# Will this change to a Trainium2 kernel pass its check?

The kernel runs 3 model parts in a row (fnetl, yuan, dsdec) on the 8 cores of one Trainium2 chip. It is written with Tile and Bass and kept as a source tree under src/, which a build step joins into one file. The check builds it, runs it in the instruction-level simulator with the race detector on, and compares the outputs with a reference. The source before the change passes.

## The change

~~~diff
--- a/src/common/places.py
+++ b/src/common/places.py
@@ -1,31 +1,31 @@
 PLACES = {
-    "f_mixed": 0, "d_lat.2": 0, "d_mix": 0, "y_recvb": 0, "d_y": 0, "d_opart": 128, "f_cos_d.3": 2560, "d_yT": 4096,
-    "vec_raw": 6656, "f_cos_t": 6784, "d_ql": 8192, "d_ctx": 8192, "d_pdiag": 8576, "y_cos_rows": 8960,
-    "f_part0": 8960, "f_y": 8960, "y_mixa": 8960, "y_sta": 8960, "d_qn": 8960, "d_krrow": 8960, "d_qr": 9088,
-    "d_krT": 9088, "d_newT": 9152, "f_xT1": 9216, "y_stalla": 9216, "parts_in": 9472, "d_part": 9472, "y_tail": 9472,
-    "vec_rows": 9856, "y_cos_rest": 10368, "f_x.3": 10496, "y_twice": 10496, "y_hsend": 11008, "y_n": 11648,
-    "f_x.1": 12544, "y_rows": 13568, "y_rsend": 13696, "f_xT0": 14592, "d_turn": 15232, "d_rope_vec": 15488,
-    "y_wu.3": 15616, "d_x4": 15616, "d_h4": 17152, "d_hid": 17920, "f_w_up.1": 21120, "f_part1": 21120,
-    "y_wd.1": 21120, "f_n": 25216, "d_wuv": 25216, "y_partb": 25216, "f_hid": 26240, "f_x.0": 27264, "f_cen": 27264,
-    "y_mallb": 27264, "d_wo.1": 27264, "f_sin_d.3": 29312, "d_latT.1": 31360, "d_pT": 31360, "f_b_b": 33408,
-    "d_wu.3": 34688, "y_wq.1": 35456, "y_mixb": 35456, "y_h2a": 35456, "y_stb": 35456, "y_ptb": 36480, "y_pa": 36480,
-    "y_sqb": 37248, "y_pta": 38528, "y_sqa": 38528, "f_recv1": 39552, "d_qrecv": 39552, "d_krraw": 40128,
-    "y_xallb": 40192, "d_pall": 40192, "d_rope_rows": 44800, "f_turned": 45056, "f_res": 46656, "y_sin_rest": 48064,
-    "y_wu.0": 48384, "d_new": 53888, "d_wd.3": 53888, "f_sin_t": 54912, "y_res": 54912, "d_h": 54912, "d_p": 54912,
-    "d_qsend": 56192, "d_rope": 56768, "d_qrp": 57024, "d_pnew": 57216, "d_which": 57408, "y_rot": 57472,
-    "y_mask": 57728, "y_wu.2": 57984, "f_cos_d.1": 63488, "y_stallb": 63488, "y_wd.4": 64512, "f_sin_d.2": 67584,
-    "d_lat.0": 68608, "d_wd.0": 68608, "f_cos_d.0": 71680, "d_wd.1": 72704, "f_g_b": 76800, "y_xalla": 76800,
-    "onesf": 78848, "y_wv.1": 79360, "y_xb": 79360, "d_sq": 80384, "d_gc": 81152, "y_xa": 82176, "d_x": 82432,
-    "ones": 83456, "y_wv.0": 83712, "y_hid": 83712, "d_wd.4": 87552, "f_sin_d.1": 87808, "d_lat.1": 87808,
-    "d_wd.5": 91648, "f_x.4": 91904, "f_x.2": 93952, "y_sin_rows": 96000, "d_ctxall": 96000, "y_wg.0": 96384,
-    "f_all1": 101888, "y_q": 101888, "d_latT.0": 101888, "d_wu.0": 101888, "y_v": 103168, "y_k": 104704,
-    "f_all0": 107008, "d_wd.2": 107392, "y_malla": 110080, "d_latT.2": 110080, "d_wu.2": 111488, "y_hall": 112128,
-    "f_cos_d.2": 117248, "y_cos": 117248, "d_rotn": 118272, "d_wg.2": 118272, "y_wk.1": 121344, "d_wkv": 121344,
-    "d_rotT": 123776, "d_wu.1": 123776, "y_wo.0": 125440, "f_w_up.0": 129536, "y_wd.2": 129920, "y_wu.1": 134016,
-    "y_resin": 139520, "d_wq.1": 139520, "d_wg.0": 139520, "y_wk.0": 140800, "y_sin": 144896, "f_w_down.0": 145536,
-    "y_wd.3": 145664, "y_wg.1": 149760, "ident": 155264, "y_wg.3": 155520, "f_w_down.1": 161024, "y_wd.5": 161024,
-    "vec": 165120, "power": 165312, "vec_blocks": 165376, "y_wg.2": 165568, "y_wo.1": 171072, "d_wo.0": 171072,
-    "f_sin_d.0": 175168, "y_wd.0": 175168, "f_recv0": 179264, "y_h": 179264, "d_wukT": 179264, "d_wg.1": 179264,
-    "d_wq.0": 181312, "y_wq.0": 184512, "d_wg.3": 184768, "f_own": 188608, "d_wuk": 188608,
+    "d_rope": 0, "d_pdiag": 0, "d_mix": 0, "d_h4": 0, "d_part": 0, "y_rot": 256, "d_gc": 256, "vec_raw": 512,
+    "y_cos": 512, "d_x4": 768, "d_rope_vec": 1152, "y_wg.3": 1280, "d_hid": 2304, "y_tail": 2304, "d_y": 2304,
+    "y_rows": 6400, "d_yT": 6400, "f_all0": 6784, "y_hsend": 6784, "y_sta": 6784, "d_sq": 6784, "y_mixa": 7040,
+    "y_sqa": 7296, "d_wuv": 7552, "y_rsend": 9600, "y_wd.3": 9600, "f_cen": 10880, "f_w_up.1": 11904, "y_q": 13696,
+    "y_hid": 13696, "f_y": 14976, "f_sin_d.2": 16000, "f_hid": 16000, "y_res": 17536, "d_h": 17536, "d_wg.2": 17536,
+    "d_qn": 18304, "d_krraw": 18304, "d_krrow": 18368, "d_qr": 18432, "d_wuk": 18816, "y_pa": 18816, "y_stb": 19584,
+    "f_x.3": 20096, "y_pta": 20864, "d_wukT": 20864, "y_sin": 21120, "y_sin_rows": 22144, "d_rope_rows": 22400,
+    "y_mask": 22656, "y_cos_rest": 22912, "y_cos_rows": 23040, "y_xa": 23040, "y_wg.2": 23296, "ident": 28800,
+    "y_wu.1": 29056, "ones": 34560, "f_all1": 34816, "y_n": 34816, "y_mallb": 34816, "d_wo.1": 34816,
+    "y_partb": 34816, "f_part0": 36864, "d_wo.0": 38912, "f_x.4": 39936, "y_twice": 39936, "f_sin_t": 41984,
+    "d_lat.0": 43008, "f_cos_d.1": 43264, "d_wd.1": 44288, "f_mixed": 47360, "y_recvb": 48384, "f_cos_t": 49920,
+    "f_w_up.0": 51200, "y_xallb": 51200, "f_w_down.0": 55296, "d_pall": 57856, "y_wg.0": 59392, "f_cos_d.2": 64896,
+    "y_wd.0": 64896, "y_hall": 68992, "d_wq.1": 68992, "d_wg.0": 68992, "f_xT1": 74112, "d_newT": 74496,
+    "d_opart": 74496, "d_krT": 74560, "y_sin_rest": 74752, "d_turn": 74880, "d_qsend": 75136, "d_ctx": 75264,
+    "vec": 75712, "f_x.0": 75904, "y_stallb": 75904, "y_xb": 76928, "onesf": 77952, "f_w_down.1": 78464, "d_x": 78464,
+    "y_wd.2": 79232, "f_xT0": 82560, "power": 83328, "y_wk.0": 83392, "y_wd.4": 83392, "f_g_b": 87488,
+    "y_wd.1": 87488, "f_res": 89536, "vec_rows": 90944, "d_ctxall": 91584, "y_wu.2": 91968, "f_sin_d.3": 97472,
+    "f_part1": 97472, "parts_in": 97472, "f_x.1": 101568, "d_ql": 103616, "y_stalla": 104384, "y_wg.1": 104640,
+    "d_which": 110144, "y_wu.3": 110208, "y_wu.0": 115712, "f_cos_d.3": 121216, "d_lat.2": 121216, "d_wd.3": 121216,
+    "f_cos_d.0": 125312, "d_wd.0": 125312, "d_pnew": 129408, "f_x.2": 129600, "y_xalla": 129600, "y_wv.1": 131648,
+    "y_ptb": 131648, "y_h2a": 131648, "y_sqb": 131648, "d_rotT": 131648, "d_wu.1": 131648, "y_mixb": 133696,
+    "f_own": 135744, "y_v": 135744, "vec_blocks": 137792, "y_wq.1": 137984, "y_wd.5": 137984, "y_wo.1": 142080,
+    "d_latT.2": 142080, "d_wu.2": 142080, "y_wq.0": 146176, "d_pT": 147584, "d_wd.2": 147584, "d_qrp": 150272,
+    "d_new": 150464, "f_sin_d.1": 151488, "d_lat.1": 151488, "d_wd.5": 151680, "f_n": 155584, "f_sin_d.0": 157632,
+    "d_rotn": 159680, "d_wg.1": 159680, "f_recv1": 162752, "y_h": 162752, "d_wkv": 162752, "d_latT.1": 165184,
+    "d_wu.0": 165184, "y_wo.0": 168000, "d_wu.3": 170688, "f_recv0": 172096, "y_k": 172096, "d_latT.0": 173376,
+    "d_wd.4": 176192, "y_wk.1": 177344, "y_resin": 181440, "d_wq.0": 181568, "d_wg.3": 181568, "y_wv.0": 182720,
+    "f_turned": 186816, "d_qrecv": 187712, "y_malla": 188288, "d_p": 188288, "f_b_b": 188416,
 }
 
--- a/src/common/stream.py
+++ b/src/common/stream.py
@@ -9,10 +9,17 @@
         self.ring = [tc.alloc_semaphore(f"stream_{i}") for i in range(RING)]
     def add(self, name, src, dst=None, clear=None):
         self.queue.append(Load(name, src, dst, clear))
+    def mark(self, name):
+        self.queue.append(name)
     def advance(self, stage):
-        now = -1 if stage is None else self.arena.plan.stages[stage]
-        while self.queue and self.arena.plan.free_after(self.queue[0].name) <= now:
+        self.now = -1 if stage is None else self.arena.plan.stages[stage]
+        while self.queue and not isinstance(self.queue[0], str) and self.arena.plan.free_after(self.queue[0].name) <= self.now:
             self.issue(self.queue.pop(0))
+    def gate(self, name, ap, stage):
+        assert self.queue[0] == name, self.queue[0]
+        self.queue.pop(0)
+        self.nc.sync.keepalive_nop([self.nc.sync.lower_ap(ap)])
+        self.advance(stage)
     def issue(self, load):
         tile = self.arena[load.name]
         sem = self.ring[self.issued % RING]
--- a/src/dsdec/plan.py
+++ b/src/dsdec/plan.py
@@ -25,7 +25,7 @@
     p.add("d_wkv", (P, KT * KVC + P - KVC), "y_attn", "d_q")
     p.add("d_gc", (B, C), "y_attn", "d_kv")
     p.add("d_wo", (P, HEADS, D), "d_in", "d_mix", parts=2)
-    p.add("d_wg", (P, KT, HIDC), "d_kv", "d_gu", parts=4)
+    p.add("d_wg", (P, KT, HIDC), ("d_kv", "d_kv", "d_attn", "d_attn"), "d_gu", parts=4)
     p.add("d_wu", (P, KT, HIDC), "d_ctx", "d_gu", parts=4)
     p.add("d_wd", (P, 6, D), "d_mix", "d_down", parts=6)
     p.add("d_rope", (P, P), "start", "d_kv")
@@ -37,7 +37,7 @@
     p.add("d_h", (P, KT, T), "d_in", "d_kv")
     p.add("d_qn", (P, HEADS, T), "d_q", "d_q")
     p.add("d_qr", (P, T), "d_q", "d_q")
-    p.add("d_qsend", (P, 8, SEND), "start", "d_q")
+    p.add("d_qsend", (P, 8, SEND), "start", "d_attn")
     p.add("d_qrecv", (P, 8, SEND), "y_qkv", "d_attn")
     p.add("d_krrow", (B, ROT), "d_kv", "d_kv")
     p.add("d_newT", (P, CT, B), "d_kv", "d_attn")
@@ -51,14 +51,14 @@
     p.add("d_pdiag", (ROWS, ROWS), "d_ctx", "d_ctx")
     p.add("d_pnew", (P, ROWS), "start", "d_ctx")
     p.add("d_which", (ROWS, B), "start", "d_ctx")
-    p.add("d_ctx", (P, 8, CT * B, 2), "d_ctx", "d_ctx")
+    p.add("d_ctx", (P, 8, CT * B, 2), "d_ctx", "d_gu")
     p.add("d_ctxall", (P, 8, CT * B, 2), "y_qkv", "d_mix")
     p.add("d_mix", (P, HEADS, T), "d_mix", "d_mix")
-    p.add("d_opart", (P, KT, T), "d_mix", "d_mix")
+    p.add("d_opart", (P, KT, T), "d_mix", "d_down")
     p.add("d_x4", (P, KT, T), "d_gu", "d_out", F32)
     p.add("d_h4", (P, KT, T), "d_gu", "d_gu")
     p.add("d_hid", (P, 6, T), "d_gu", "d_down")
-    p.add("d_part", (P, KT, T), "d_down", "d_down")
+    p.add("d_part", (P, KT, T), "d_down", "d_out")
     p.add("d_pall", (P, 8, KT, T), "d_gu", "d_out")
     p.add("d_yT", (P, KT, T), "d_out", "d_out")
     p.add("d_y", (T, D), "d_out", "d_out")
--- a/src/fnetl/plan.py
+++ b/src/fnetl/plan.py
@@ -23,13 +23,13 @@
     p.add("f_n", (ROWS, D), "f_dft", "f_dft")
     p.add("f_res", (P, DT * ROWS + PAD), "start", "f_out")
     for c in range(CHUNKS):
-        p.add(f"f_xT{c}", (P, KC, ROWS), "f_dft", "f_up")
+        p.add(f"f_xT{c}", (P, KC, ROWS), "f_dft", "f_down")
         p.add(f"f_all{c}", (P, 8, KC, ROWS), "f_dft", "f_up")
-        p.add(f"f_part{c}", (P, 8, KC, ROWS), "f_down", "f_down")
+        p.add(f"f_part{c}", (P, 8, KC, ROWS), "f_down", "f_out")
         p.add(f"f_recv{c}", (P, 8 * KC * ROWS + PAD), "start", "f_out")
     p.add("f_hid", (P, HT, T), "f_up", "f_down")
     p.add("f_cen", (ROWS, D), "f_out", "f_out", F32)
-    p.add("f_y", (ROWS, D), "f_out", "f_out")
+    p.add("f_y", (ROWS, D), "f_out", "y_attn")
 def loads(s, ins):
     s.add("f_cos_t", ins["fnetl_cos_t"][:, :])
     s.add("f_sin_t", ins["fnetl_sin_t"][:, :])
@@ -38,13 +38,13 @@
         for name, key in (("f_cos_d", "fnetl_cos_d"), ("f_sin_d", "fnetl_sin_d")):
             s.add(f"{name}.{i}", ins[key].rearrange("(p k) d -> p k d", p=P)[:, 2 * i : 2 * i + 2, :])
     in_parts(s, ins, "f_w_up", "fnetl_w_m0up", DT, 2)
-    in_parts(s, ins, "f_w_down", "fnetl_w_m0down", HT, 2)
 def in_parts(s, ins, name, key, tiles, parts):
     src = ins[key].rearrange("(p k) n -> p k n", p=P)
     per = tiles // parts
     for i in range(parts):
         s.add(f"{name}.{i}", src[:, per * i : per * (i + 1), :])
-def rows(s, ins):
+def late_loads(s, ins):
+    in_parts(s, ins, "f_w_down", "fnetl_w_m0down", HT, 2)
     s.add("f_g_b", ins["fnetl_g_b0"].rearrange("(o d) -> o d", o=1).to_broadcast([ROWS, D]))
     s.add("f_b_b", ins["fnetl_b_b0"].rearrange("(o d) -> o d", o=1).to_broadcast([ROWS, D]))
 
--- a/src/schedule.py
+++ b/src/schedule.py
@@ -26,6 +26,11 @@
     dplan.buffers(p)
     p.place()
     return p
+def gated_waits(s, ex, first, mark, ap, stage):
+    def last():
+        ex.wait(first + CHUNKS - 1)
+        s.gate(mark, ap, stage)
+    return [lambda c=c: ex.wait(first + c) for c in range(CHUNKS - 1)] + [last]
 def fnetl(tc, a, s, pool, ins, y0):
     nc = tc.nc
     outs_of = [a[f"f_all{c}"][:] for c in range(CHUNKS)] + [fmlp.received(a, c) for c in range(CHUNKS)]
@@ -45,7 +50,7 @@
         tables.masks(tc, a)
         dtables.build(tc, a)
         tables.ropes(tc, a)
-        fmlp.up(tc, a, [lambda c=c: ex.wait(c) for c in range(CHUNKS)])
+        fmlp.up(tc, a, gated_waits(s, ex, 0, "x1", a[f"f_all{CHUNKS - 1}"][:], "f_dft"))
         s.advance("f_up")
         for c in range(CHUNKS):
             fmlp.down(tc, a, c)
@@ -54,7 +59,7 @@
         s.advance("f_down")
         for k in range(8):
             qkv.fold(tc, a, "y_wq", k)
-        ffinish.run(tc, a, pool, [lambda c=c: ex.wait(CHUNKS + c) for c in range(CHUNKS)])
+        ffinish.run(tc, a, pool, gated_waits(s, ex, CHUNKS, "parts", fmlp.received(a, CHUNKS - 1), "f_down"))
         enter.scaled(tc, a, pool)
         ex.send(4, a["y_hall"][:], a["y_hsend"][:], GATHER, "R p k t -> S p R k t")
         enter.residual(tc, a)
@@ -65,7 +70,7 @@
         ex.send(6, y0[:, :], a["f_y"][:], GATHER, "R p d -> S (R p) d")
         for i in (4, 5, 6):
             ex.wait(i)
-    s.advance("f_out")
+    s.gate("y0", a["y_hall"][:], "f_out")
 def mlp_pieces(tc, a, ex, pool):
     def project():
         ex.wait(2)
@@ -159,18 +164,26 @@
     s.advance("b_rows")
     ex.wait(2)
     output.final(tc, a, outs[2])
+def load_order(s, ins):
+    fplan.loads(s, ins)
+    s.mark("x1")
+    fplan.late_loads(s, ins)
+    yplan.loads(s, ins)
+    yplan.attention_weights(s, ins)
+    yplan.gate_weights(s, ins)
+    s.mark("parts")
+    yplan.up_weights(s, ins)
+    s.mark("y0")
+    yplan.down_weights(s, ins)
+    dplan.cache_loads(s, ins)
+    dplan.weights(s, ins)
 def program(tc, ins, outs):
     nc = tc.nc
     with tc.tile_pool(name="arena", bufs=1) as sbuf, tc.tile_pool(name="banks", bufs=8, space=bass.MemoryType.PSUM) as psum, tc.tile_pool(name="small", bufs=2) as small, tc.tile_pool(name="work", bufs=1) as work:
         pool = Scratch(small, work)
         a = Arena(tc, make_plan(), sbuf, psum)
         s = Stream(tc, a)
-        fplan.loads(s, ins)
-        fplan.rows(s, ins)
-        yplan.loads(s, ins)
-        yplan.weights(s, ins)
-        dplan.cache_loads(s, ins)
-        dplan.weights(s, ins)
+        load_order(s, ins)
         y0 = nc.dram_tensor("y0_all", [640, 1024], BF16)
         y1 = nc.dram_tensor("y1_all", [8, 128, 3, 256], BF16)[:, :, :, :]
         with tc.manual_schedule(engines=ENGINES):
--- a/src/yuan/plan.py
+++ b/src/yuan/plan.py
@@ -16,7 +16,7 @@
     p.add("y_wo", (P, KT, 256), "start", "y_down", parts=2)
     p.add("y_wg", (P, KT, HIDC), "start", "d_mix", parts=4)
     p.add("y_wu", (P, KT, HIDC), "start", "d_mix", parts=4)
-    p.add("y_wd", (P, 6, D), "f_out", "d_down", parts=6)
+    p.add("y_wd", (P, 6, D), ("y_qkv",) * 3 + ("y_attn",) * 3, "d_down", parts=6)
     for n in ("y_cos", "y_sin"):
         p.add(f"{n}_rows", (P, 2, 64), "start", "f_up")
         p.add(f"{n}_rest", (64, 64), "start", "f_up")
@@ -25,8 +25,8 @@
     p.add("y_rot", (P, P), "start", "y_qkv")
     p.add("y_mask", (P, P), "start", "y_o")
     p.add("y_n", (80, 1024), "f_out", "f_out")
-    p.add("y_hsend", (P, 8, TOK), "f_out", "f_out")
-    p.add("y_rsend", (P, 4, 2, 2, TOK), "f_out", "f_out")
+    p.add("y_hsend", (P, 8, TOK), "f_out", "y_qkv")
+    p.add("y_rsend", (P, 4, 2, 2, TOK), "f_out", "y_qkv")
     p.add("y_hall", (P, 8, 8, TOK), "f_dft", "y_qkv")
     p.add("y_resin", (P, 8, 2, TOK), "f_dft", "y_qkv")
     p.add("y_res", (P, 2, T), "y_qkv", "y_down")
@@ -36,13 +36,13 @@
     p.add("y_v", (P, 3, HEADS * P), "y_qkv", "y_o")
     p.add("y_pta", (P, 3, P), "y_attn", "y_attn")
     p.add("y_ptb", (P, HEADS, 2, 256), "y_attn", "y_o")
-    p.add("y_mixa", (P, HEADS, 64), "y_attn", "y_attn")
-    p.add("y_mixb", (P, HEADS, 256), "y_attn", "y_o")
+    p.add("y_mixa", (P, HEADS, 64), "y_attn", "y_gu")
+    p.add("y_mixb", (P, HEADS, 256), "y_attn", "y_down")
     for g, n in (("a", 64), ("b", 256)):
         stage = {"a": "y_o", "b": "y_down"}[g]
         p.add(f"y_x{g}", (P, 2, n), stage, "b_rows")
         p.add(f"y_sq{g}", (P, 2, n), stage, stage)
-        p.add(f"y_st{g}", (1, n), stage, stage, F32)
+        p.add(f"y_st{g}", (1, n), stage, {"a": "y_down", "b": "d_kv"}[g], F32)
     p.add("y_h2a", (P, 8, 2, 64), "y_gu", "y_gu")
     p.add("y_malla", (P, 8, HEADS, 64), "y_qkv", "y_down")
     p.add("y_mallb", (P, 8, HEADS, 256), "y_qkv", "y_down")
@@ -53,15 +53,15 @@
     p.add("parts_in", (P, 8, KT, NEXT), "y_qkv", "d_gu")
     p.add("y_recvb", (P, 8, 2, BULK), "d_gu", "b_rows")
     p.add("y_hid", (P, 6, T), "y_gu", "d_down")
-    p.add("y_pa", (P, KT, NEXT), "y_down", "y_down")
-    p.add("y_partb", (P, 8, 2, BULK), "d_gu", "b_rows")
+    p.add("y_pa", (P, KT, NEXT), "y_down", "d_q")
+    p.add("y_partb", (P, 8, 2, BULK), "d_gu", "d_out")
     p.add("y_rows", (P, 3, 256), "b_rows", "b_rows")
     p.add("y_tail", (NEXT, D), "b_rows", "b_rows")
 def loads(s, ins):
     for name, key in (("y_cos", "yuan_cos"), ("y_sin", "yuan_sin")):
         s.add(f"{name}_rows", ins[key][:256, :].rearrange("(t p) e -> p t e", p=P))
         s.add(f"{name}_rest", ins[key][256:, :])
-def weights(s, ins):
+def attention_weights(s, ins):
     for w in "qkv":
         src = ins[f"yuan_w_{w}"].rearrange("(h p k) n -> p h k n", h=2, p=P)
         for h in range(2):
@@ -69,7 +69,10 @@
     src = ins["yuan_w_o"].rearrange("(k p) n -> p k n", p=P)
     for h in range(2):
         s.add(f"y_wo.{h}", src[:, 8 * h : 8 * h + 8])
+def gate_weights(s, ins):
     by_block(s, ins, "y_wg", "yuan_w_gate", 2)
+def up_weights(s, ins):
     by_block(s, ins, "y_wu", "yuan_w_up", 2)
+def down_weights(s, ins):
     by_rows(s, ins, "y_wd", "yuan_w_down", 6)
 
~~~

## Review

Nothing has been printed yet beyond the change itself, which replaces the placement table, adds gates to the load stream and alters lifetimes. Which files make up src/, so that the stream, plan and exchange code can be opened?

~~~text
$ wc -l src/*
    1 src/NAME
  206 src/build.py
   72 src/common/arena.py
   16 src/common/base.py
   55 src/common/consts.py
   20 src/common/exchange.py
    6 src/common/gates.py
    5 src/common/halfturn.py
   32 src/common/norms.py
   10 src/common/ordering.py
    9 src/common/pe.py
   30 src/common/places.py
    9 src/common/rows.py
   26 src/common/softmax.py
   35 src/common/stream.py
   40 src/dsdec/attend.py
   26 src/dsdec/cache.py
   18 src/dsdec/config.py
   30 src/dsdec/newkey.py
   17 src/dsdec/normed.py
   45 src/dsdec/output.py
   79 src/dsdec/plan.py
   37 src/dsdec/query.py
   22 src/dsdec/tables.py
   12 src/fnetl/config.py
   53 src/fnetl/dft.py
   26 src/fnetl/finish.py
   27 src/fnetl/mlp.py
   49 src/fnetl/plan.py
    8 src/main.py
  195 src/schedule.py
   57 src/yuan/attend.py
   15 src/yuan/config.py
   24 src/yuan/enter.py
   26 src/yuan/finish.py
   50 src/yuan/mlp.py
   14 src/yuan/oproj.py
   74 src/yuan/plan.py
   46 src/yuan/qkv.py
   20 src/yuan/tables.py
 1542 total
~~~

The list shows 40 files of 1542 lines in all, with src/common/arena.py at 72 lines holding the arena. How does the arena turn names, stages and PLACES into addresses, and does it assert that live tiles do not overlap?

~~~text
$ cat -n src/common/arena.py | sed -n '1,72p'
1	from src.common.base import BF16, F32, P
2	from src.common.places import PLACES
3	SBUF_BYTES = 188 * 1024
4	BANK_BYTES = 2048
5	BANKS = 8
6	def size_of(dtype):
7	    return 4 if dtype == F32 else 2
8	class Buffer:
9	    def __init__(self, name, shape, dtype, first, last):
10	        self.name, self.shape, self.dtype, self.first, self.last, self.at = name, list(shape), dtype, first, last, None
11	        n = size_of(dtype)
12	        for s in self.shape[1:]:
13	            n *= s
14	        self.bytes = (n + 63) // 64 * 64
15	    def meets(self, other):
16	        return self.first <= other.last and other.first <= self.last
17	class Plan:
18	    def __init__(self, stages):
19	        self.stages = {s: i for i, s in enumerate(stages)}
20	        self.buffers, self.parts = {}, {}
21	    def add(self, name, shape, first, last, dtype=BF16, parts=1):
22	        assert name not in self.parts, name
23	        self.parts[name] = parts
24	        shape = list(shape)
25	        if parts > 1:
26	            assert shape[1] % parts == 0
27	            shape[1] //= parts
28	        for i in range(parts):
29	            one = f"{name}.{i}" if parts > 1 else name
30	            born = first[i] if isinstance(first, tuple) else first
31	            self.buffers[one] = Buffer(one, shape, dtype, self.stages[born], self.stages[last])
32	    def place(self):
33	        buffers = list(self.buffers.values())
34	        assert PLACES.keys() == self.buffers.keys(), sorted(PLACES.keys() ^ self.buffers.keys())
35	        for b in buffers:
36	            b.at = PLACES[b.name]
37	            assert b.at + b.bytes <= SBUF_BYTES, f"{b.name} ends at {b.at + b.bytes}"
38	        for i, b in enumerate(buffers):
39	            for o in buffers[:i]:
40	                assert not (b.meets(o) and b.at < o.at + o.bytes and o.at < b.at + b.bytes), f"{b.name} and {o.name} collide"
41	    def free_after(self, name):
42	        b = self.buffers[name]
43	        older = [o.last for o in self.buffers.values() if o is not b and o.at < b.at + b.bytes and b.at < o.at + o.bytes and o.last < b.first]
44	        return max(older, default=-1)
45	class Arena:
46	    def __init__(self, tc, plan, sbuf, psum):
47	        self.tc, self.plan, self.sbuf, self.psum, self.tiles = tc, plan, sbuf, psum, {}
48	    def __getitem__(self, name):
49	        if name not in self.tiles:
50	            b = self.plan.buffers[name]
51	            self.tiles[name] = self.sbuf.tile(b.shape, b.dtype, name=name, offset=b.at)
52	        return self.tiles[name]
53	    def at(self, name, k):
54	        parts = self.plan.parts[name]
55	        if parts == 1:
56	            return self[name][:, k]
57	        per = self.plan.buffers[f"{name}.0"].shape[1]
58	        return self[f"{name}.{k // per}"][:, k % per]
59	    def bank(self, shape, dtype=F32, name="bank"):
60	        n = 1
61	        for s in shape[1:]:
62	            n *= s
63	        assert n * size_of(dtype) <= BANK_BYTES and shape[0] <= P
64	        return self.psum.tile(list(shape), dtype, name=name, tag="bank")
65	class Scratch:
66	    def __init__(self, small, work):
67	        self.small, self.work = small, work
68	    def tile(self, shape, dtype, name):
69	        n = size_of(dtype)
70	        for s in shape[1:]:
71	            n *= s
72	        return (self.work if n > 1024 else self.small).tile(shape, dtype, name=name)
~~~

The same list shows src/schedule.py at 195 lines, where the change inserts its gates. In what order do the stages, sends, waits and stream advances run before the change?

~~~text
$ cat -n src/schedule.py | sed -n '1,80p'
1	from concourse import bass
2	from src.common import consts
3	from src.common.arena import Arena, Plan, Scratch
4	from src.common.base import BF16, ENGINES
5	from src.common.exchange import exchange
6	from src.common.ordering import Filler
7	from src.common.softmax import normalized
8	from src.common.stream import Stream
9	from src.dsdec import attend as dattend, cache, newkey, output, query, tables as dtables
10	from src.dsdec import plan as dplan
11	from src.dsdec.config import ROWS, SCALE
12	from src.fnetl import dft, finish as ffinish, mlp as fmlp
13	from src.fnetl import plan as fplan
14	from src.fnetl.config import CHUNKS
15	from src.yuan import attend, enter, finish as yfinish, mlp as ymlp, oproj, qkv, tables
16	from src.yuan import plan as yplan
17	from src.yuan.mlp import SLOTS
18	STAGES = ("start", "f_dft", "f_up", "f_down", "f_out", "y_qkv", "y_attn", "y_o", "y_gu", "y_down",
19	          "d_in", "d_q", "d_kv", "d_attn", "d_ctx", "d_mix", "d_gu", "d_down", "b_rows", "d_out", "end")
20	GATHER, TO_EACH = "repeat", "rearrange"
21	def make_plan():
22	    p = Plan(STAGES)
23	    consts.plan(p, "start", "end")
24	    fplan.buffers(p)
25	    yplan.buffers(p)
26	    dplan.buffers(p)
27	    p.place()
28	    return p
29	def fnetl(tc, a, s, pool, ins, y0):
30	    nc = tc.nc
31	    outs_of = [a[f"f_all{c}"][:] for c in range(CHUNKS)] + [fmlp.received(a, c) for c in range(CHUNKS)]
32	    outs_of += [a["y_hall"][:], a["y_resin"][:], y0[:, :]]
33	    with exchange(tc, outs_of, len(outs_of)) as ex:
34	        dft.turn_tables(nc, a)
35	        dft.mix_positions(nc, a)
36	        halves = dft.mix_features(nc, a)
37	        consts.widen(tc, a)
38	        dft.norm(nc, a, pool, halves)
39	        for c in range(CHUNKS):
40	            dft.turn_norm(nc, a, c)
41	            ex.send(c, a[f"f_all{c}"][:], a[f"f_xT{c}"][:], GATHER, "R p k t -> S p R k t")
42	        dft.residual(nc, a)
43	        s.advance("f_dft")
44	        consts.turn_blocks(tc, a)
45	        tables.masks(tc, a)
46	        dtables.build(tc, a)
47	        tables.ropes(tc, a)
48	        fmlp.up(tc, a, [lambda c=c: ex.wait(c) for c in range(CHUNKS)])
49	        s.advance("f_up")
50	        for c in range(CHUNKS):
51	            fmlp.down(tc, a, c)
52	            flat = a[f"f_part{c}"][:].rearrange("p s k t -> p s (k t)")
53	            ex.send(CHUNKS + c, fmlp.received(a, c), flat, TO_EACH, "R p S x -> S p R x")
54	        s.advance("f_down")
55	        for k in range(8):
56	            qkv.fold(tc, a, "y_wq", k)
57	        ffinish.run(tc, a, pool, [lambda c=c: ex.wait(CHUNKS + c) for c in range(CHUNKS)])
58	        enter.scaled(tc, a, pool)
59	        ex.send(4, a["y_hall"][:], a["y_hsend"][:], GATHER, "R p k t -> S p R k t")
60	        enter.residual(tc, a)
61	        ex.send(5, a["y_resin"][:].rearrange("p r m t -> p r (m t)"), a["y_rsend"][:].rearrange("p s d m t -> p (s d) (m t)"), TO_EACH, "R p S x -> S p R x")
62	        for w in "kv":
63	            for k in range(8):
64	                qkv.fold(tc, a, f"y_w{w}", k)
65	        ex.send(6, y0[:, :], a["f_y"][:], GATHER, "R p d -> S (R p) d")
66	        for i in (4, 5, 6):
67	            ex.wait(i)
68	    s.advance("f_out")
69	def mlp_pieces(tc, a, ex, pool):
70	    def project():
71	        ex.wait(2)
72	        oproj.run(tc, a, "b")
73	        ex.send(3, a["y_xallb"][:], a["y_xb"][:], GATHER, "R p m t -> S p R m t")
74	        ex.send(4, a["y_stallb"][:], a["y_stb"][:], GATHER, "R p t -> S (R p) t")
75	    def scale():
76	        ex.wait(3)
77	        ex.wait(4)
78	        ymlp.scale_input(tc, a, pool, "b")
79	    mlp = [project, scale] + [lambda j=j: ymlp.gate_up_b(tc, a, pool, j) for j in range(6)]
80	    return Filler(mlp + [lambda r=r, m=m: ymlp.down_b(tc, a, r, m) for r, m in SLOTS])
~~~

Arena lines 38 to 40 assert that no two tiles live in common stages overlap, and free_after takes the latest older overlapping stage; schedule lines 29 to 68 give the fnetl order. How does the stream issue a load, with which queue, semaphore and wait?

~~~text
$ cat -n src/common/stream.py | sed -n '1,35p'
1	from src.common.base import P
2	RING = 10
3	class Load:
4	    def __init__(self, name, src, dst, clear):
5	        self.name, self.src, self.dst, self.clear = name, src, dst, clear
6	class Stream:
7	    def __init__(self, tc, arena):
8	        self.tc, self.nc, self.arena, self.queue, self.issued = tc, tc.nc, arena, [], 0
9	        self.ring = [tc.alloc_semaphore(f"stream_{i}") for i in range(RING)]
10	    def add(self, name, src, dst=None, clear=None):
11	        self.queue.append(Load(name, src, dst, clear))
12	    def advance(self, stage):
13	        now = -1 if stage is None else self.arena.plan.stages[stage]
14	        while self.queue and self.arena.plan.free_after(self.queue[0].name) <= now:
15	            self.issue(self.queue.pop(0))
16	    def issue(self, load):
17	        tile = self.arena[load.name]
18	        sem = self.ring[self.issued % RING]
19	        self.issued += 1
20	        if load.clear:
21	            self.nc.gpsimd.memset(load.clear(tile), 0.0)
22	        with self.tc.tile_critical(name=f"load_{self.issued}", done={(sem, 16): [tile]}):
23	            self.nc.sync.dma_start(out=load.dst(tile) if load.dst else tile[:], in_=load.src).then_inc(sem, 16)
24	def by_block(s, ins, name, key, step):
25	    w = ins[key].rearrange("(b p m) n -> p b m n", p=P, m=2)
26	    for i in range(8 // step):
27	        view = lambda t: t[:].rearrange("p (b m) n -> p b m n", m=2)
28	        s.add(name if step == 8 else f"{name}.{i}", w[:, i * step : (i + 1) * step], view)
29	def by_rows(s, ins, name, key, tiles):
30	    w = ins[key]
31	    rows = w.shape[0]
32	    for i in range(tiles):
33	        n = min(P, rows - P * i)
34	        clear = (lambda t, n=n: t[: P - n, :, :]) if n < P else None
35	        s.add(f"{name}.{i}", w[P * i : P * i + n, :], lambda t, n=n: t[P - n :, 0, :], clear)
~~~

stream.py lines 12 to 23 issue loads on nc.sync in queue order. The end of schedule.py has not been shown. How does the program create the stream, the drams and the manual schedule?

~~~text
$ cat -n src/schedule.py | sed -n '159,195p'
159	    s.advance("b_rows")
160	    ex.wait(2)
161	    output.final(tc, a, outs[2])
162	def program(tc, ins, outs):
163	    nc = tc.nc
164	    with tc.tile_pool(name="arena", bufs=1) as sbuf, tc.tile_pool(name="banks", bufs=8, space=bass.MemoryType.PSUM) as psum, tc.tile_pool(name="small", bufs=2) as small, tc.tile_pool(name="work", bufs=1) as work:
165	        pool = Scratch(small, work)
166	        a = Arena(tc, make_plan(), sbuf, psum)
167	        s = Stream(tc, a)
168	        fplan.loads(s, ins)
169	        fplan.rows(s, ins)
170	        yplan.loads(s, ins)
171	        yplan.weights(s, ins)
172	        dplan.cache_loads(s, ins)
173	        dplan.weights(s, ins)
174	        y0 = nc.dram_tensor("y0_all", [640, 1024], BF16)
175	        y1 = nc.dram_tensor("y1_all", [8, 128, 3, 256], BF16)[:, :, :, :]
176	        with tc.manual_schedule(engines=ENGINES):
177	            consts.build(tc, a)
178	            me = nc.gpsimd.partition_id()
179	            nc.gpsimd.dma_start(out=a["f_own"][:], in_=ins["fnetl_x"][bass.ds(me * 80, 80), :])
180	            consts.load(tc, a, ins)
181	            dtables.load(nc, nc.gpsimd, a, ins)
182	            ffinish.pads(nc, a)
183	            s.advance(None)
184	            s.advance("start")
185	            fnetl(tc, a, s, pool, ins, y0)
186	        windows = [a[n][:] for n in ("y_malla", "y_xalla", "y_mallb", "y_xallb", "y_stallb", "y_stalla", "parts_in", "d_qrecv", "d_ctxall")]
187	        with exchange(tc, windows, 10) as ex, tc.manual_schedule(engines=ENGINES):
188	            qkv.run(tc, a, pool)
189	            s.advance("y_qkv")
190	            cached, mlp = Filler(cache.pieces(tc, a)), mlp_pieces(tc, a, ex, pool)
191	            last_tokens(tc, a, s, ex, pool, cached, mlp)
192	            nc.sync.dma_start(out=outs[0][:, :], in_=y0[:, :])
193	            dsdec(tc, a, s, ex, pool, cached, mlp)
194	        with exchange(tc, [a["y_recvb"][:], y1.rearrange("r p t c -> r p (t c)"), a["d_pall"][:]], 3) as ex, tc.manual_schedule(engines=ENGINES):
195	            ends(tc, a, s, ex, pool, mlp, y1, outs)
~~~

The change moves yplan.loads behind the mark x1, passed inside fmlp.up, while schedule line 47 runs tables.ropes earlier. Which tiles does src/yuan/tables.py read there?

~~~text
$ cat -n src/yuan/tables.py | sed -n '1,20p'
1	from src.common.base import ALU, BF16, P
2	from src.common.halfturn import half_turn
3	from src.common.pe import flip
4	from src.yuan.config import MASKED, TILES
5	def masks(tc, a):
6	    nc = tc.nc
7	    half_turn(nc, a["y_rot"][:], 64)
8	    nc.gpsimd.memset(a["y_mask"][:], 0.0)
9	    nc.gpsimd.affine_select(out=a["y_mask"][:], in_=a["y_mask"][:], pattern=[[-1, P]], base=0, channel_multiplier=1, compare_op=ALU.is_ge, fill=MASKED)
10	def ropes(tc, a):
11	    nc = tc.nc
12	    for out in ("y_cos", "y_sin"):
13	        twice = a["y_twice"]
14	        for half in range(2):
15	            nc.gpsimd.tensor_copy(twice[:, :2, half, :], a[f"{out}_rows"][:])
16	            nc.gpsimd.tensor_copy(twice[:64, 2, half, :], a[f"{out}_rest"][:])
17	        bank = a.bank((P, 320), BF16)
18	        for t, (lo, n) in enumerate(TILES):
19	            flip(nc, bank[:, lo : lo + n], twice[:n, t, :, :].rearrange("p h e -> p (h e)"), a["ident"][:n, :n])
20	        nc.vector.tensor_copy(a[out][:], bank[:])
~~~

The yuan tables at lines 15 and 16 read rows and rest tiles, filled by yplan.loads. Schedule line 48 hands the waits to fmlp.up, and the change puts a gate in the last of them. Where in src/fnetl/mlp.py are those waits called, and what else does the code there read or emit?

~~~text
$ cat -n src/fnetl/mlp.py | sed -n '1,27p'
1	from src.common.base import ACT, P
2	from src.common.consts import column
3	from src.common.pe import chain
4	from src.fnetl.config import CHUNKS, DT, HALF, HT, KC, ROWS
5	def up(tc, a, waits):
6	    nc = tc.nc
7	    banks = [[a.bank((P, 4, ROWS)) for _ in range(2)] for _ in range(HT)]
8	    for c in range(CHUNKS):
9	        waits[c]()
10	        for m in range(HT):
11	            for h in range(2):
12	                pairs = [(a.at("f_w_up", KC * c + j)[:, m::HT], a[f"f_all{c}"][:, 4 * h : 4 * h + 4, j, :]) for j in range(KC)]
13	                chain(nc, banks[m][h][:], pairs, first=c == 0, last=c == CHUNKS - 1)
14	    for m in range(HT):
15	        for h in range(2):
16	            out = a["f_hid"][:, m, h * HALF : (h + 1) * HALF].rearrange("p (r t) -> p r t", r=4)
17	            nc.scalar.activation(out, banks[m][h][:], ACT.Gelu_apprx_tanh, bias=column(a, "fnetl_b_m0up", m))
18	def down(tc, a, c):
19	    nc = tc.nc
20	    for j in range(KC):
21	        for h in range(2):
22	            bank = a.bank((P, 4, ROWS))
23	            cols = slice(h * HALF, (h + 1) * HALF)
24	            chain(nc, bank[:], ((a.at("f_w_down", m)[:, KC * c + j :: DT], a["f_hid"][:, m, cols]) for m in range(HT)))
25	            (nc.vector.tensor_copy if h else nc.scalar.copy)(a[f"f_part{c}"][:, 4 * h : 4 * h + 4, j, :], bank[:])
26	def received(a, c):
27	    return a[f"f_recv{c}"][:, : 8 * KC * ROWS].rearrange("p (r x) -> p r x", r=8)
~~~

Hazard list so far: ropes reading unloaded tables, a gate that blocks sync, and lost lifetimes. Schedule line 176 opens manual_schedule with ENGINES, whose list has not been shown. Which engines does it name in src/, and where else is the order of emission set?

~~~text
$ grep -rnE 'ENGINES|manual_schedule|nc\.sync\.|queue=|Filler|tile_critical' src
src/schedule.py:4:from src.common.base import BF16, ENGINES
src/schedule.py:6:from src.common.ordering import Filler
src/schedule.py:80:    return Filler(mlp + [lambda r=r, m=m: ymlp.down_b(tc, a, r, m) for r, m in SLOTS])
src/schedule.py:93:    attention = Filler(bulk.pieces())
src/schedule.py:176:        with tc.manual_schedule(engines=ENGINES):
src/schedule.py:187:        with exchange(tc, windows, 10) as ex, tc.manual_schedule(engines=ENGINES):
src/schedule.py:190:            cached, mlp = Filler(cache.pieces(tc, a)), mlp_pieces(tc, a, ex, pool)
src/schedule.py:192:            nc.sync.dma_start(out=outs[0][:, :], in_=y0[:, :])
src/schedule.py:194:        with exchange(tc, [a["y_recvb"][:], y1.rearrange("r p t c -> r p (t c)"), a["d_pall"][:]], 3) as ex, tc.manual_schedule(engines=ENGINES):
src/common/base.py:7:ENGINES = {getattr(mybir.EngineType, n) for n in ("PE", "Activation", "DVE", "Pool", "SP")}
src/common/stream.py:22:        with self.tc.tile_critical(name=f"load_{self.issued}", done={(sem, 16): [tile]}):
src/common/stream.py:23:            self.nc.sync.dma_start(out=load.dst(tile) if load.dst else tile[:], in_=load.src).then_inc(sem, 16)
src/common/ordering.py:1:class Filler:
src/dsdec/output.py:45:    nc.sync.dma_start(out=out[:, :], in_=a["d_y"][:])
src/yuan/finish.py:22:            tc.nc.sync.dma_start(out=cols, in_=src[t, :n, h])
src/yuan/finish.py:26:    nc.sync.dma_start(out=out[BULK:, :], in_=a["y_tail"][:])
~~~

How the check reports reads of unwritten memory is open. Which lines of the libraries and their stubs name an uninitialised or unwritten read?

~~~text
$ grep -rnE '[Uu]ninit|unwritten|never been written|read before|before it is written|stale read' lib/concourse
(library or docs, not printed)
~~~

bass_interp_rust.pyi line 462 says a read of unwritten bytes raises by default. ENGINES at base.py line 7 names PE, Activation, DVE, Pool and SP. How do the libraries' docs describe manual_schedule order and a tile read ahead of its write?

~~~text
$ grep -rnE 'manual_schedule|no (earlier|previous|prior) write|without (a )?writ|unwritten|uninitiali[sz]ed|before (it|they|any).{0,20}writ' docs
(library or docs, not printed)
~~~

docs 02-tile.md line 184 says each listed engine issues in written order while Tile adds the data waits. The dsdec tables run just before the ropes, at schedule line 46, and write rope tiles. Does src/dsdec/tables.py write any of the yuan rows or rest tiles, or read a tile that now also loads behind the mark x1?

~~~text
$ cat -n src/dsdec/tables.py | sed -n '1,22p'
1	from src.common.base import ALU, BF16, P
2	from src.common.halfturn import half_turn
3	from src.common.pe import flip
4	def load(nc, queue, a, ins):
5	    for j, key in enumerate(("dsdec_cos", "dsdec_sin")):
6	        queue.dma_start(out=a["d_rope_rows"][j : j + 1, :, :], in_=ins[key][:, :].unsqueeze(1).to_broadcast([1, 4, 32]))
7	def build(tc, a):
8	    nc = tc.nc
9	    turn, rope, vec = a["d_turn"], a["d_rope"], a["d_rope_vec"]
10	    nc.gpsimd.memset(turn[:], 0.0)
11	    half_turn(nc, turn[0:64, 0:64], 32)
12	    half_turn(nc, turn[64:128, 64:128], 32)
13	    bank = a.bank((P, 2), BF16)
14	    flip(nc, bank[:], a["d_rope_rows"][:].rearrange("j i r -> j (i r)"), a["ident"][:2, :2])
15	    nc.vector.tensor_copy(vec[:], bank[:])
16	    nc.vector.tensor_scalar(turn[:], turn[:], vec[:, 1:2], None, ALU.mult)
17	    nc.vector.scalar_tensor_tensor(rope[:], a["ident"][:], vec[:, 0:1], turn[:], ALU.mult, ALU.add)
18	    nc.gpsimd.memset(a["d_which"][:], 0.0)
19	    for b in range(3):
20	        nc.gpsimd.memset(a["d_which"][32 * b : 32 * b + 32, b : b + 1], 1.0)
21	    for name in ("d_qsend", "d_ql", "d_qrp", "d_new", "d_pnew"):
22	        nc.gpsimd.memset(a[name][:], 0.0)
~~~

The dft code runs ahead of the mark x1, and f_w_down, f_g_b and f_b_b now load behind it. Does src/fnetl/dft.py read one of those three tiles, or other tiles whose load is now behind the mark?

~~~text
$ cat -n src/fnetl/dft.py | sed -n '1,53p'
1	from src.common.base import ACT, ALU, BF16, P
2	from src.common.consts import EPS, column
3	from src.common.norms import layer_stats
4	from src.common.pe import chain, flip, weave
5	from src.fnetl.config import D, DT, KC, ROWS, TT
6	def turn_tables(nc, a):
7	    for j, (name, sign) in enumerate((("f_cos_t", 1.0), ("f_sin_t", -1.0))):
8	        bank = a.bank((P, TT, ROWS), BF16)
9	        for t in range(TT):
10	            flip(nc, bank[:, t, :], a[name][:, t::TT], a["ident"][:ROWS, :ROWS])
11	        nc.vector.tensor_scalar(a["f_turned"][:, :, j * ROWS : (j + 1) * ROWS], bank[:], sign, None, ALU.mult)
12	def mix_positions(nc, a):
13	    banks = [a.bank((P, n, 2 * ROWS)) for n in (3, 3, 2)]
14	    steps = []
15	    for t in range(TT):
16	        for k in range(DT):
17	            steps.append((banks[k // 3][:, k % 3, :], a.at("f_x", t)[:, k::DT], a["f_turned"][:, t, :], t == 0 and k % 3 == 0))
18	    weave(nc, steps)
19	    for i, bank in enumerate(banks):
20	        n = bank.shape[1]
21	        (nc.vector.tensor_copy if i % 2 else nc.scalar.copy)(a["f_mixed"][:, 3 * i : 3 * i + n, :], bank[:])
22	def mix_features(nc, a):
23	    halves = [a.bank((ROWS, 512)) for _ in range(2)]
24	    cols = [slice(h * 512, h * 512 + 512) for h in range(2)]
25	    for h, bank in enumerate(halves):
26	        chain(nc, bank[:], [(a["ident"][:ROWS, :ROWS], a["f_own"][:, cols[h]])], last=False)
27	    for k in range(DT):
28	        for j, w in enumerate(("f_cos_d", "f_sin_d")):
29	            for h, bank in enumerate(halves):
30	                lhsT = a["f_mixed"][:, k, j * ROWS : (j + 1) * ROWS]
31	                chain(nc, bank[:], [(lhsT, a.at(w, k)[:, cols[h]])], first=False, last=k == DT - 1 and j == 1)
32	    return halves
33	def norm(nc, a, pool, halves):
34	    mean, rstd = layer_stats(nc, a, pool, [h[:] for h in halves], ROWS, EPS)
35	    shift = pool.tile([ROWS, 1], a["vec"].dtype, name="f_shift")
36	    nc.vector.scalar_tensor_tensor(shift[:], mean, -1.0, rstd, ALU.mult, ALU.mult)
37	    nc.vector.tensor_scalar(a["f_n"][:, :512], halves[0][:], mean, rstd, ALU.subtract, ALU.mult)
38	    nc.scalar.activation(a["f_n"][:, 512:], halves[1][:], ACT.Identity, bias=shift[:], scale=rstd)
39	def turn_norm(nc, a, c):
40	    bank = a.bank((P, KC, ROWS), BF16)
41	    for j in range(KC):
42	        flip(nc, bank[:, j, :], a["f_n"][:, KC * c + j :: DT], a["ident"][:ROWS, :ROWS])
43	    for j in range(KC):
44	        k = KC * c + j
45	        g = column(a, "fnetl_g_a0", k)
46	        if j % 2:
47	            nc.scalar.activation(a[f"f_xT{c}"][:, j, :], bank[:, j, :], ACT.Identity, bias=column(a, "fnetl_b_a0", k), scale=g)
48	        else:
49	            nc.vector.tensor_scalar(a[f"f_xT{c}"][:, j, :], bank[:, j, :], g, column(a, "fnetl_b_a0", k), ALU.mult, ALU.add)
50	def residual(nc, a):
51	    for k in range(DT):
52	        c, j = k // KC, k % KC
53	        nc.vector.tensor_scalar(a["f_res"][:, ROWS * k : ROWS * (k + 1)], a[f"f_xT{c}"][:, j, :], column(a, "fnetl_b_m0down", k), None, ALU.add)
~~~

dft.py, printed last, names none of f_w_down, f_g_b and f_b_b, and dsdec/tables.py names no yuan rows or rest tile. So the ropes read stays unguarded. Still open: whether each lengthened lifetime in the plans matches its last reader, and whether Tile refuses the read earlier. What does the check report?

## Verdict

1. The change splits the sync load queue with marks x1, parts and y0. fplan.loads stays ahead of x1; f_w_down, f_g_b, f_b_b and yplan.loads go behind it. advance now stops at a string.
2. Before, advance(None) and advance("start") could issue y_cos_rows, y_cos_rest, y_sin_rows and y_sin_rest ahead of fnetl. tile_critical with done on the stream semaphore (stream.py 22 to 23) gave their reader a write to wait for.
3. Now x1 is popped inside fmlp.up, in the last wait (fnetl/mlp.py 9). schedule.py 47 runs tables.ropes before line 48 calls fmlp.up. yuan/tables.py 15 and 16 copy the rows and rest tiles on gpsimd, so the copies are written before their loads. Pool is in ENGINES (base.py 7) and keeps written order; Tile likely sees the load as a later overwrite. No wait can supply the data.
4. dsdec/tables.py and dft.py fill none of these tiles; the dft code reads none of the loads behind x1.
5. Overlap: arena.py 38 to 40 assert on declared stages. Whether each declared stage covers the last real access was not worked through: open. The gate names f_all1 after ex.wait(1); a block there is open but likely harmless.
6. Heaviest risk: step 3. The simulator raises on a read of unwritten bytes by default (bass_interp_rust.pyi 462). A refusal by Tile at build is not excluded. Result: bad read.

Forecast: bad read.

## The check

~~~text
tile_stack_fnetl_yuan_dsdec.py: 38 modules, 1398 lines
E   concourse.bass_interp.WorkerFailure: Worker process crashed during simulation: 1 (exit code 1), 5 (exit code 1), 7 (exit code 1)
E   Worker 1 raised RuntimeError: Attempt to read data for sbuf tensor y_cos_rows_431 (id: 61) accessed memory that's uninitialized [len(self.mem_ids) = 256]
E   caused by RuntimeError: in instruction I-432: OpDebugInfo(OpDebugInfoData { op_name: None, tensorizer_id: None, filename: Some("tile_stack_fnetl_yuan_dsdec.py"), lineno: Some(1097), bass_funcname: Some("yuan_tables__ropes"), kernel_name: Some("test_tile_stack_fnetl_yuan_dsdec:timed_kernel"), 
E   (The other workers' errors are in this exception's `raised`, and on stderr.)
1 failed
~~~

## Finding the cause

The message names y_cos_rows, unwritten when read in ropes at src/yuan/tables.py, which matches the fault traced earlier. Which lines of the changed src/schedule.py hold the load order and the marks, for a patch that moves yplan.loads ahead of x1?

~~~text
$ grep -rnE 's\.mark|_loads\(|\.loads\(|load_order|_weights\(|s\.gate|gated_waits' src/schedule.py
29:def gated_waits(s, ex, first, mark, ap, stage):
32:        s.gate(mark, ap, stage)
53:        fmlp.up(tc, a, gated_waits(s, ex, 0, "x1", a[f"f_all{CHUNKS - 1}"][:], "f_dft"))
62:        ffinish.run(tc, a, pool, gated_waits(s, ex, CHUNKS, "parts", fmlp.received(a, CHUNKS - 1), "f_down"))
73:    s.gate("y0", a["y_hall"][:], "f_out")
101:    attend.last_mix(nc, a, attend.last_weights(nc, a, pool, bank))
167:def load_order(s, ins):
168:    fplan.loads(s, ins)
169:    s.mark("x1")
170:    fplan.late_loads(s, ins)
171:    yplan.loads(s, ins)
172:    yplan.attention_weights(s, ins)
173:    yplan.gate_weights(s, ins)
174:    s.mark("parts")
175:    yplan.up_weights(s, ins)
176:    s.mark("y0")
177:    yplan.down_weights(s, ins)
178:    dplan.cache_loads(s, ins)
186:        load_order(s, ins)
~~~

The grep showed load_order from line 167 on, with yplan.loads at line 171 behind the mark x1 at line 169. The patch moves that one line ahead of the mark and leaves the late weights gated. Does the check then pass, or does another hazard of the change appear?

The message names an uninitialised read of y_cos_rows in yuan_tables__ropes, the copy at src/yuan/tables.py line 15. The load of that tile is added by yplan.loads, which the change put at src/schedule.py line 171, behind s.mark("x1") at line 169. Stream.advance stops at a mark, and gate pops x1 in the last wait of fmlp.up (line 53). ropes is called ahead of fmlp.up, so its gpsimd copies are emitted while the four table loads still stand in the queue, and no earlier write exists for Tile to order them behind. Before the change no mark stood in the queue, and the tables were issued by the advances at the start. The line that set it off is the mark x1 placed ahead of yplan.loads.

~~~diff
--- a/src/schedule.py
+++ b/src/schedule.py
@@ -166,9 +166,9 @@
     output.final(tc, a, outs[2])
 def load_order(s, ins):
     fplan.loads(s, ins)
+    yplan.loads(s, ins)
     s.mark("x1")
     fplan.late_loads(s, ins)
-    yplan.loads(s, ins)
     yplan.attention_weights(s, ins)
     yplan.gate_weights(s, ins)
     s.mark("parts")
~~~

The check likely passes: the four table tiles start in the stage start, so the advances at the beginning issue their loads ahead of ropes, while f_w_down, f_g_b, f_b_b and the yuan weights stay behind x1. Lifetimes not traced could still fail.

~~~text
tile_stack_fnetl_yuan_dsdec.py: 38 modules, 1398 lines
Relative error of output 0 in the simulator: 3.906e-03
Relative error of output 1 in the simulator: 7.314e-03
Relative error of output 2 in the simulator: 7.976e-03
1 passed
~~~

The fix was run again with one part left out at a time (lines of the changed kernel):
- src/schedule.py:169: needed; without it: E   AssertionError: Releasing unallocated Tile BassTileRelease(name='I-3625', opcode='TileRelease', engine=EngineType.SP, debug=OpDebugInfo(op_name=None, tensorizer_id=None, filename='
- src/schedule.py:171: not needed, the check passes without it.

What is left of the fix, which passes:

~~~diff
--- a/src/schedule.py
+++ b/src/schedule.py
@@ -166,6 +166,7 @@
     output.final(tc, a, outs[2])
 def load_order(s, ins):
     fplan.loads(s, ins)
+    yplan.loads(s, ins)
     s.mark("x1")
     fplan.late_loads(s, ins)
     yplan.loads(s, ins)
~~~

## Why

The change puts yplan.loads behind the mark x1 in the stream's queue. Stream.advance stops at a mark, and gate removes x1 in the last wait of fmlp.up, while src/schedule.py calls tables.ropes ahead of fmlp.up. The gpsimd copies in src/yuan/tables.py are therefore emitted while the load of y_cos_rows is still queued; the failing run names that tile, in ropes, as uninitialized. Moving only that call ahead of x1 passes, and so does keeping a second call behind the mark. With the call left out on both sides, the check stops with another message, "Releasing unallocated Tile". In these runs, ropes failed when its table loads stood only behind a mark removed after it; what held was a load of each table queued with no mark ahead of it.

Read before the verdict: src/common/arena.py:1-72, src/schedule.py:1-80, src/common/stream.py:1-35, src/schedule.py:159-195, src/yuan/tables.py:1-20, src/fnetl/mlp.py:1-27, src/dsdec/tables.py:1-22, src/fnetl/dft.py:1-53.
